# Will this change to a Trainium2 kernel pass its check?

The kernel runs 3 model parts in a row (pythia1b, helium, granmoe) on the 8 cores of one Trainium2 chip. It is written with Tile and Bass and kept as a source tree under src/, which a build step joins into one file. The check builds it, runs it in the instruction-level simulator with the race detector on, and compares the outputs with a reference. The source before the change passes.

## The change

~~~diff
--- a/src/common/exchange.py
+++ b/src/common/exchange.py
@@ -31,6 +31,23 @@
             else:
                 masks = (get_cc_xor_peer_info(arm.logical + r, r).peer_dma_mask for r in range(1, CORES))
                 self.cc.wait_inc(sem, 2 * sum(mask.bit_count() for mask in masks), acquire=[dst[:, :, :, :]])
+    def rounds(self, dsts, src):
+        for dst in dsts:
+            sem = self.cc.sems[self.slot]
+            self.slot += 1
+            inc = self.cc.remote_dma_broadcast_einops(dst[:], src, remote_sem=sem, repeat="R p n -> S p R n")
+            self.cc.wait_inc(sem, inc, acquire=[dst[:]], block_collective=True)
+    def probe(self, order):
+        base = self.slot
+        self.slot += 7
+        for arm in self.k.tc.SwitchCoreId([ENG.Pool], n=ARMS):
+            rank = arm.logical % CORES
+            if rank:
+                peer = get_cc_xor_peer_info(arm.logical, rank)
+                self.cc.remote_sem_update(self.cc.sems[base + rank - 1], pid=peer.peer_pid, routing_id=peer.peer_routing_id, dma_engine_mask=peer.peer_dma_mask)
+            else:
+                for r in order:
+                    self.cc.wait_inc(self.cc.sems[base + r - 1], get_cc_xor_peer_info(arm.logical + r, r).peer_dma_mask.bit_count(), block_collective=True)
     def at_home(self, *engines):
         for arm in self.k.tc.SwitchCoreId(engines, n=ARMS):
             if arm.logical % CORES == 0:
--- a/src/schedule.py
+++ b/src/schedule.py
@@ -1,7 +1,7 @@
 from src.common import rows, setup
 from src.common.exchange import Exchange
 from src.common.kernel import Kernel
-from src.common.names import ACT, ENG
+from src.common.names import ACT, BF, ENG
 from src.common.order import Section, wait
 from src.granmoe import keys, load as granmoe_load, mix as granmoe_mix, norm as granmoe_norm, output, project as granmoe_project
 from src.granmoe import rotation, scores as granmoe_scores
@@ -16,15 +16,17 @@
     k = Kernel(tc, ins, outs)
     setup.place(k)
     k.py, k.he, k.gr = PythiaPlan(k), HeliumPlan(k), GranmoePlan(k)
+    k.rd = [k.arena.place("early", 50176 + 3072 * i, f"rd{i}", [128, 8, 192], BF, (11, 11)) for i in range(3)]
     targets = [*k.py.recv[LATE], *k.py.recv[EARLY], *k.py.y, k.he.last_recv, k.he.recv, k.gr.recv, k.he.rows, k.py.rows[EARLY]]
     with tc.manual_schedule():
-        k.x = Exchange(k, [t[:] for t in targets] + [k.py.late_rows[:, :, :, :]], 15)
+        k.x = Exchange(k, [t[:] for t in targets] + [k.py.late_rows[:, :, :, :]] + [t[:] for t in k.rd], 28)
         first_rows(k)
         attention_and_late_rows(k)
         late_exchange(k)
         helium(k)
         granmoe(k)
         ends(k)
+        k.x.rounds(k.rd, k.gr.part[:])
         k.x.close()
     k.arena.close()
 def first_rows(k):
~~~

## Review

The change adds three broadcast exchanges after ends(k), with a probe method and 28 semaphores instead of 15. The first question, from the hunk in src/common/exchange.py, is how the Exchange class allocates, waits on and closes its semaphores.

~~~text
$ cat -n src/common/exchange.py | sed -n '1,70p'
1	from concourse.replica_groups import get_cc_xor_peer_info
2	from src.common.names import CORES, ENG
3	ALL = [list(range(CORES))]
4	ARMS = 128
5	class Exchange:
6	    def __init__(self, k, targets, slots):
7	        self.k = k
8	        self.guard = k.tc.collective(replica_groups=ALL, shared_outs=targets, sems=slots)
9	        self.cc = self.guard.__enter__()
10	        self.slot = 0
11	    def close(self):
12	        self.guard.__exit__(None, None, None)
13	    def send(self, dst, src, **pattern):
14	        sem = self.cc.sems[self.slot]
15	        self.slot += 1
16	        inc = self.cc.remote_dma_broadcast_einops(dst, src, remote_sem=sem, **pattern)
17	        self.cc.wait_inc(sem, inc, acquire=[dst])
18	    def scatter_parts(self, dst, src):
19	        self.send(dst, src, rearrange="R p S t -> S p R t")
20	    def gather_tiles(self, dst, src):
21	        self.send(dst, src, repeat="R p t -> S p R t")
22	    def send_home(self, dst, src, cols):
23	        sem = self.cc.sems[self.slot]
24	        self.slot += 1
25	        for arm in self.k.tc.SwitchCoreId([ENG.Pool], n=ARMS):
26	            rank = arm.logical % CORES
27	            if rank:
28	                peer = get_cc_xor_peer_info(arm.logical, rank)
29	                for h in range(2):
30	                    self.cc.remote_dma(dst[:, h, rank, cols], src[:, h, 0, cols], remote_sem=sem, pid=peer.peer_pid, routing_id=peer.peer_routing_id, dma_engine_mask=peer.peer_dma_mask)
31	            else:
32	                masks = (get_cc_xor_peer_info(arm.logical + r, r).peer_dma_mask for r in range(1, CORES))
33	                self.cc.wait_inc(sem, 2 * sum(mask.bit_count() for mask in masks), acquire=[dst[:, :, :, :]])
34	    def at_home(self, *engines):
35	        for arm in self.k.tc.SwitchCoreId(engines, n=ARMS):
36	            if arm.logical % CORES == 0:
37	                yield
~~~

Exchange enters one collective with all targets as shared_outs, and each send takes one semaphore with one wait (lines 7-17). Hazards so far: the rd bytes at 50176 shared with another tile, the source k.gr.part overwritten, unwritten or freed, a semaphore count met by other increments, and a block_collective wait that blocks Pool. Starting from the hunk in src/schedule.py, what runs before rounds, and does printed code call probe?

~~~text
$ cat -n src/schedule.py | sed -n '12,91p'
12	from src.pythia1b.config import EARLY, LATE
13	from src.pythia1b.plan import Plan as PythiaPlan
14	EVEN, ODD = range(0, 16, 2), range(1, 16, 2)
15	def run(tc, ins, outs):
16	    k = Kernel(tc, ins, outs)
17	    setup.place(k)
18	    k.py, k.he, k.gr = PythiaPlan(k), HeliumPlan(k), GranmoePlan(k)
19	    targets = [*k.py.recv[LATE], *k.py.recv[EARLY], *k.py.y, k.he.last_recv, k.he.recv, k.gr.recv, k.he.rows, k.py.rows[EARLY]]
20	    with tc.manual_schedule():
21	        k.x = Exchange(k, [t[:] for t in targets] + [k.py.late_rows[:, :, :, :]], 15)
22	        first_rows(k)
23	        attention_and_late_rows(k)
24	        late_exchange(k)
25	        helium(k)
26	        granmoe(k)
27	        ends(k)
28	        k.x.close()
29	    k.arena.close()
30	def first_rows(k):
31	    weights = load.weights(k)
32	    setup.early(k)
33	    with Section(k) as s:
34	        load.rows(k, s)
35	        k.stream.batch(s, k.small[0], k.vectors[0].loads(), k.nc.scalar)
36	        k.stream.batch(s, k.small[1], k.vectors[1].loads() + load.angles(k) + granmoe_load.angles(k), k.nc.sync)
37	        k.stream.run(s, weights)
38	        norm.emit(k, s)
39	    load.residual(k)
40	    project.emit(k)
41	    rotation.emit(k)
42	def attention_and_late_rows(k):
43	    p = k.py
44	    with Section(k) as s:
45	        k.stream.run(s, helium_load.gate_up(k, 0))
46	        scores.emit(k, s)
47	        up.tiles(k, s, LATE, (0, 1, 2))
48	        mix.turn(k, s, LATE)
49	        up.tiles(k, s, LATE, (3,))
50	        mix.values(k, s, LATE)
51	        up.tiles(k, s, LATE, (4,))
52	        mix.turn(k, s, EARLY)
53	        up.tiles(k, s, LATE, (5,))
54	        mix.values(k, s, EARLY)
55	        up.tiles(k, s, LATE, (6, 7))
56	        s.frees(k.mark["scores"], p.q, p.k)
57	    with Section(k) as s:
58	        k.stream.run(s, granmoe_load.cache(k, "v"))
59	        k.stream.run(s, granmoe_load.projections(k))
60	        tables.residual(k, s)
61	    for j, which in enumerate((EVEN, ODD)):
62	        with Section(k) as s:
63	            down.tiles(k, s, LATE, which)
64	        k.x.scatter_parts(p.recv[LATE][j][:], p.part[LATE][j][:])
65	def late_exchange(k):
66	    p = k.py
67	    with Section(k) as s:
68	        up.tiles(k, s, EARLY, (0, 1, 2))
69	        fold.tile(k, s, LATE, 0)
70	    k.x.gather_tiles(p.y[0][:], p.own[LATE][0][:])
71	    with Section(k) as s:
72	        fold.tile(k, s, LATE, 1)
73	    k.x.gather_tiles(p.y[1][:], p.own[LATE][1][:])
74	    with Section(k) as s:
75	        up.tiles(k, s, EARLY, (3, 4))
76	        wait(k.nc.sync, k.mark["hid", EARLY, 4])
77	        k.stream.run(s, helium_load.gate_up(k, 1))
78	        up.tiles(k, s, EARLY, (5, 6, 7))
79	        rows.turn(k, s, p.own[LATE], p.rows[LATE], (0, 1))
80	        k.nc.scalar.preload_act_table(ACT.Sqrt)
81	def helium(k):
82	    with Section(k) as s:
83	        gains = helium_norm.gains(k, s)
84	        gate.emit(k, s, gains, helium_norm.squares(k, s), range(4))
85	    with Section(k) as s:
86	        gate.emit(k, s, None, None, range(4, 7))
87	        keys.pad(k, s)
88	        k.stream.run(s, helium_load.down(k))
89	        k.stream.run(s, granmoe_load.cache(k, "k"))
90	        k.stream.run(s, granmoe_load.output(k))
91	    with Section(k) as s:
~~~

Printed lines 12-91 hold no call of probe, but they break off inside helium; run puts rounds between ends(k) and k.x.close(). The rest of the file follows from the names granmoe and ends in run: what touches k.gr.part, what do ends and granmoe leave unfinished on the engines, and is probe called there?

~~~text
$ cat -n src/schedule.py | sed -n '91,165p'
91	    with Section(k) as s:
92	        helium_down.tiles(k, s, range(8))
93	    k.x.send(k.he.last_recv[:], k.he.last[:], repeat="R p d t -> S p R d t")
94	    with Section(k) as s:
95	        helium_down.tiles(k, s, range(8, 16))
96	        output.zeros(k, s)
97	    k.x.send(k.he.recv[:], k.he.part[:], rearrange="R p (S a) t -> S p R a t")
98	def granmoe(k):
99	    p, he = k.py, k.he
100	    k.x.send_home(p.late_rows, p.rows[LATE], slice(0, 256))
101	    with Section(k) as s:
102	        down.tiles(k, s, EARLY, EVEN)
103	    k.x.scatter_parts(p.recv[EARLY][0][:], p.part[EARLY][0][:])
104	    out = k.outs[0]
105	    rows.store(k, [ENG.SP], [(k.nc.sync, p.rows[LATE][:], out[192:384, 0:256]), (k.nc.sync, p.late_rows[:, :, 1:8], out[192:384, 256:])])
106	    with Section(k) as s:
107	        keys.pairs(k, s, range(12))
108	        down.tiles(k, s, EARLY, ODD[:3])
109	        h, squared = granmoe_norm.rows(k, s)
110	        down.tiles(k, s, EARLY, ODD[3:4])
111	        root = granmoe_norm.root(k, s, squared)
112	        there = granmoe_project.emit(k, s, h, root)
113	        marks = [helium_fold.tile(k, s, 0)]
114	        new = granmoe_project.turn(k, s, there)
115	        marks.append(helium_fold.tile(k, s, 1))
116	        there = granmoe_scores.emit(k, s)
117	        rows.turn(k, s, he.own, he.rows, (0, 1), *marks)
118	        down.tiles(k, s, EARLY, ODD[4:6])
119	    with Section(k) as s:
120	        there = granmoe_mix.turn(k, s, there)
121	        down.tiles(k, s, EARLY, ODD[6:7])
122	        there = granmoe_mix.values(k, s, there, new)
123	        down.tiles(k, s, EARLY, ODD[7:8])
124	    k.x.scatter_parts(p.recv[EARLY][1][:], p.part[EARLY][1][:])
125	    with Section(k) as s:
126	        output.project(k, s, there)
127	    k.x.send(k.gr.recv[:], k.gr.part[:], repeat="R p n -> S p R n")
128	    k.x.send_home(he.rows, he.rows, slice(0, 256))
129	def ends(k):
130	    p = k.py
131	    with Section(k) as s:
132	        fold.tile(k, s, EARLY, 0)
133	    with Section(k) as s:
134	        there = fold.tile(k, s, EARLY, 1)
135	        rows.turn(k, s, p.own[EARLY], p.rows[EARLY], (0, 1), there)
136	    k.x.send_home(p.rows[EARLY], p.rows[EARLY], slice(0, 256))
137	    with Section(k) as s:
138	        output.finish(k, s)
139	    k.nc.scalar.dma_start(out=k.outs[2][:, :], in_=k.gr.rows[:])
140	    rows.store(k, [ENG.SP, ENG.Activation], [(k.nc.sync, k.he.rows[:], k.outs[1][:, :]), (k.nc.scalar, p.rows[EARLY][:], k.outs[0][0:192, :])])
~~~

The rest of src/schedule.py holds no call of probe; line 127 sends k.gr.part with the einops pattern that rounds uses, and line 138 runs output.finish before the new rounds. From those names: who writes k.gr.part, and does output.finish rewrite or release it or k.gr.recv?

~~~text
$ cat -n src/granmoe/output.py | sed -n '1,60p'
1	from src.common import evacuate, fold, matmul, transpose
2	from src.common.names import ALU, P
3	from src.common.order import wait
4	from src.granmoe.config import K, RESIDUAL, ROWS
5	def zeros(k, s):
6	    nc, p = k.nc, k.gr
7	    k.mark["qb0"] = k.dve.up(nc.vector.memset(p.qb[:], 0.0))
8	    k.mark["mix0"] = k.dve.up(nc.vector.memset(p.mix[:], 0.0))
9	    s.frees(k.mark["qb0"], p.qb)
10	    s.frees(k.mark["mix0"], p.mix)
11	def project(k, s, there):
12	    nc, p = k.nc, k.gr
13	    bank = k.banks.next(s)
14	    for d in range(K):
15	        done = matmul.group(k, bank, bank.f[:, ROWS * d:ROWS * (d + 1)], [(p.w_o[:, g, P * d:P * (d + 1)], p.mix[:, g, :]) for g in range(2)], there)
16	    sent = evacuate.copy(k, nc.vector, bank, done, p.part[:], bank.f[:, 0:K * ROWS])
17	    s.frees(done, p.mix, p.w_o)
18	    s.frees(sent, p.part)
19	def finish(k, s):
20	    nc, p = k.nc, k.gr
21	    bank = k.banks.next(s)
22	    done = fold.parts(k, bank, bank.f[:, 0:K * ROWS], [p.recv[:, r, :] for r in range(8)])
23	    wait(nc.vector, done)
24	    summed = bank.f[:, 0:K * ROWS].rearrange("p (c b) -> p c b", c=K)
25	    bank.free = there = k.dve.up(nc.vector.scalar_tensor_tensor(out=p.y2[:], in0=summed, scalar=RESIDUAL, in1=p.y1[:], op0=ALU.mult, op1=ALU.add))
26	    s.frees(done, p.recv)
27	    s.frees(there, p.y1, p.y2)
28	    bank = k.banks.next(s)
29	    turned = transpose.into(k, bank, [(bank.b[0:ROWS, P * c:P * (c + 1)], p.y2[:, c, :]) for c in range(K)], P, there)
30	    there = evacuate.copy(k, nc.vector, bank, turned, p.rows[:], bank.b[0:ROWS, :])
31	    s.frees(turned, p.y2)
32	    s.frees(there, p.rows)
~~~

The three files read so far do not show placement of the rd tiles' neighbours. The diff places rd0 to rd2 in region early from byte 50176 to 59392 with the last argument (11, 11). Which lines of src place tiles, with which offsets and phases, and where are place and close defined?

~~~text
$ grep -rnE 'arena|\.place\(|def place|"early"' src
src/schedule.py:17:    setup.place(k)
src/schedule.py:29:    k.arena.close()
src/common/arena.py:8:    "early": 61440,
src/common/arena.py:19:        self.guard = nc.sbuf_tensor("arena", [128, sum(REGIONS.values())], mybir.dt.uint8)
src/common/arena.py:28:    def place(self, region, at, name, shape, dtype, phases):
src/common/setup.py:4:def place(k):
src/common/setup.py:5:    place = k.arena.place
src/common/vectors.py:8:        place = k.arena.place
src/common/kernel.py:2:from src.common.arena import Arena
src/common/kernel.py:9:        self.arena = Arena(tc.nc)
src/pythia1b/plan.py:5:        a = k.arena.place
src/pythia1b/plan.py:6:        self.w_k = a("early", 0, "w_k", [P, K, 256], BF, (0, 2))
src/pythia1b/plan.py:7:        self.w_q = a("early", 8192, "w_q", [P, K, 256], BF, (0, 2))
src/pythia1b/plan.py:8:        self.w_v = a("early", 16384, "w_v", [P, K, 256], BF, (0, 2))
src/pythia1b/plan.py:9:        self.x = [a("early", 24576 + 4096 * i, f"x{i}", [P, 2048], BF, (0, 1)) for i in range(3)]
src/pythia1b/plan.py:10:        self.xt = a("early", 36864, "xt", [P, K, ROWS], BF, (1, 2))
src/pythia1b/plan.py:11:        self.ha = a("early", 49152, "ha", [P, K, ROWS], BF, (1, 2))
src/pythia1b/plan.py:35:        self.recv[0] = [a(*at, f"recv0{j}", [P, 8, HALF], BF, life) for j, (at, life) in enumerate(((("att", 2304), (7, 11)), (("early", 8192), (10, 11))))]
src/pythia1b/plan.py:38:        self.rows = [a("early", 32768, "rows0", [Q, 2, 8, 256], BF, (10, 11)), a("small", 8448, "rows1", [Q, 2, 1, 256], BF, (6, 11))]
src/granmoe/plan.py:5:        a = k.arena.place
src/granmoe/plan.py:15:        self.kt = a("early", 0, "g_kt", [P, PAIRS, KEYS], BF, (9, 10))
src/granmoe/plan.py:16:        self.y1 = a("early", 14336, "g_y1", [P, K, ROWS], BF, (10, 11))
src/granmoe/plan.py:17:        self.sq = a("early", 14720, "g_sq", [P, K, ROWS], BF, (10, 10))
src/granmoe/plan.py:18:        self.h = a("early", 15104, "g_h", [P, K, ROWS], BF, (10, 10))
src/granmoe/plan.py:19:        self.root = a("early", 15488, "g_root", [P, ROWS], F32, (10, 10))
src/granmoe/plan.py:20:        self.qkv = a("early", 15584, "g_qkv", [P, 2, ROWS], BF, (10, 10))
src/granmoe/plan.py:21:        self.qb = a("early", 15680, "g_qb", [P, PAIRS * 52], BF, (10, 10))
src/granmoe/plan.py:22:        self.vn = a("early", 16928, "g_vn", [ROWS, 64], BF, (10, 10))
src/granmoe/plan.py:23:        self.p = a("early", 17056, "g_p", [48, KEYS], BF, (10, 10))
src/granmoe/plan.py:24:        self.pt = a("early", 17728, "g_pt", [P, 3, 48], BF, (10, 10))
src/granmoe/plan.py:25:        self.mix = a("early", 18016, "g_mix", [P, 2, ROWS], BF, (10, 10))
src/granmoe/plan.py:26:        self.y2 = a("early", 18112, "g_y2", [P, K, ROWS], BF, (11, 11))
src/granmoe/plan.py:27:        self.rows = a("early", 18496, "g_rows", [ROWS, 1024], BF, (11, 11))
src/granmoe/plan.py:28:        self.soft = a("early", 20544, "g_soft", [48, 4], F32, (10, 10))
src/build.py:3:The modules import each other as usual, by full path: "from src.common.arena import place", "from src.common import arena".
src/build.py:181:    def place(name):
src/helium/plan.py:5:        a = k.arena.place
src/helium/plan.py:6:        self.w_gate = [a("early", at, f"w_gate{i}", [P, K, PARTS[i][1]], BF, (3, 8)) for i, at in enumerate((0, 32768))]
src/helium/plan.py:7:        self.w_up = [a("early", at, f"h_w_up{i}", [P, K, PARTS[i][1]], BF, (3, 8)) for i, at in enumerate((16384, 44544))]
src/helium/plan.py:10:        self.g = [a("early", 56320 + 768 * i, f"g{i}", [P, ROWS], F32, (8, 8)) for i in range(2)]
(43 lines in all)
~~~

Lines 16 to 18 of src/granmoe/output.py write p.part by a copy on nc.vector and name it in s.frees; finish names recv, y1, y2 and rows there and leaves part out. The grep put the regions, the early size 61440 and place in src/common/arena.py. What does place do with offsets and phases, and how does Tile order neighbours?

~~~text
$ cat -n src/common/arena.py | sed -n '1,60p'
1	from concourse import mybir
2	from src.common.names import BF, F32
3	REGIONS = {
4	    "const": 2816,
5	    "late": 12288,
6	    "small": 12288,
7	    "mlp": 73728,
8	    "early": 61440,
9	    "hm": 12288,
10	    "att": 14592,
11	    "hid": 6144,
12	    "part": 12288,
13	    "tail": 4864,
14	}
15	class Arena:
16	    def __init__(self, nc):
17	        self.nc = nc
18	        self.base, at = (nc.sbuf_base + 31) // 32 * 32, 0
19	        self.guard = nc.sbuf_tensor("arena", [128, sum(REGIONS.values())], mybir.dt.uint8)
20	        self.guard.__enter__()
21	        self.start = {}
22	        for name, size in REGIONS.items():
23	            self.start[name] = at
24	            at += size
25	        self.placed = []
26	    def close(self):
27	        self.guard.__exit__(None, None, None)
28	    def place(self, region, at, name, shape, dtype, phases):
29	        size = {BF: 2, F32: 4}[dtype]
30	        for n in shape[1:]:
31	            size *= n
32	        assert at % 32 == 0 and at + size <= REGIONS[region], (name, at, size, REGIONS[region])
33	        lo = self.start[region] + at
34	        for other, a, b, life in self.placed:
35	            if lo < b and a < lo + size:
36	                assert phases[0] > life[1] or life[0] > phases[1], f"{name} {phases} meets {other} {life}"
37	        self.placed.append((name, lo, lo + size, phases))
38	        return self.nc.alloc_sbuf_tensor_at(name, shape, dtype, offset=self.base + lo)
~~~

The grep for arena showed that the plans use a short name a for place and omitted some placements as its pattern looked for quoted early. Which tiles of the granmoe and helium plans lie where, with which phases, in particular g_part, he.recv, he.rows, and anything in early from 50176 to 59392?

~~~text
$ grep -rnE '=.*\ba\(|ROWS =|place\("|K =|PART' src/helium/plan.py
2:from src.helium.config import FF, K, PARTS, ROWS
6:        self.w_gate = [a("early", at, f"w_gate{i}", [P, K, PARTS[i][1]], BF, (3, 8)) for i, at in enumerate((0, 32768))]
7:        self.w_up = [a("early", at, f"h_w_up{i}", [P, K, PARTS[i][1]], BF, (3, 8)) for i, at in enumerate((16384, 44544))]
8:        self.w_down = [a("mlp", 8192 * (1 + i), f"h_w_down{i}", [P, 2, 2048], BF, (8, 9)) for i in range(3)]
10:        self.g = [a("early", 56320 + 768 * i, f"g{i}", [P, ROWS], F32, (8, 8)) for i in range(2)]
11:        self.u = [a("early", 57856 + 768 * i, f"u{i}", [P, ROWS], F32, (8, 8)) for i in range(2)]
12:        self.root = a("early", 59392, "root", [P, ROWS], F32, (8, 8))
13:        self.sq = [a("hm", 9216 + 1536 * i, f"sq{i}", [P, 4, ROWS], BF, (8, 8)) for i in range(2)]
14:        self.h = [a("part", 6144 + 3072 * j, f"h{j}", [P, 8, ROWS], BF, (8, 8)) for j in range(2)]
15:        self.hid = [a("hid", 384 * f, f"h_hid{f}", [P, ROWS], BF, (8, 9)) for f in range(len(FF))]
16:        self.part = a("part", 6144, "h_part", [P, 16, ROWS], BF, (9, 10))
17:        self.recv = a("late", 0, "h_recv", [P, 8, 2, ROWS], BF, (9, 11))
18:        self.last = a("small", 11520, "last_part", [P, 8, 24], BF, (9, 10))
19:        self.last_recv = a("small", 0, "last_recv", [P, 8, 8, 24], BF, (0, 10))
20:        self.own = [a("small", 7680 + 384 * j, f"h_own{j}", [P, ROWS], BF, (10, 11)) for j in range(2)]
21:        self.rows = a("early", 24576, "h_rows", [96, 2, 8, 256], BF, (10, 11))
~~~

The same question for the granmoe side, from the name k.gr.part in the diff: at which region, offset and phases does src/granmoe/plan.py place part and recv, and do the phases of part reach phase 11, where the new broadcasts read it?

~~~text
$ cat -n src/granmoe/plan.py | sed -n '1,35p'
1	from src.common.names import BF, F32, P
2	from src.granmoe.config import K, KEYS, PAIRS, ROWS
3	class Plan:
4	    def __init__(self, k):
5	        a = k.arena.place
6	        self.w_q = a("tail", 0, "g_w_q", [P, K, P], BF, (0, 10))
7	        self.w_kv = a("tail", 2048, "g_w_kv", [P, K, P], BF, (0, 10))
8	        self.rot = a("tail", 4096, "g_rot", [P, 3, P], BF, (0, 10))
9	        self.sel = a("hid", 0, "g_sel", [P, 2, P], BF, (0, 2))
10	        self.swp = a("hid", 512, "g_swp", [P, 2, P], BF, (0, 2))
11	        self.angles = a("hid", 1024, "g_angles", [P, 2, 32], BF, (0, 2))
12	        self.w_o = a("mlp", 36864, "g_w_o", [P, 2, 1024], BF, (8, 10))
13	        self.keys = [a("hm", 3072 * j, f"g_keys{j}", [P, 24, 64], BF, (8, 9)) for j in range(3)]
14	        self.v = [a("att", 5376 + 3072 * j, f"g_v{j}", [P, 24, 64], BF, (5, 10)) for j in range(3)]
15	        self.kt = a("early", 0, "g_kt", [P, PAIRS, KEYS], BF, (9, 10))
16	        self.y1 = a("early", 14336, "g_y1", [P, K, ROWS], BF, (10, 11))
17	        self.sq = a("early", 14720, "g_sq", [P, K, ROWS], BF, (10, 10))
18	        self.h = a("early", 15104, "g_h", [P, K, ROWS], BF, (10, 10))
19	        self.root = a("early", 15488, "g_root", [P, ROWS], F32, (10, 10))
20	        self.qkv = a("early", 15584, "g_qkv", [P, 2, ROWS], BF, (10, 10))
21	        self.qb = a("early", 15680, "g_qb", [P, PAIRS * 52], BF, (10, 10))
22	        self.vn = a("early", 16928, "g_vn", [ROWS, 64], BF, (10, 10))
23	        self.p = a("early", 17056, "g_p", [48, KEYS], BF, (10, 10))
24	        self.pt = a("early", 17728, "g_pt", [P, 3, 48], BF, (10, 10))
25	        self.mix = a("early", 18016, "g_mix", [P, 2, ROWS], BF, (10, 10))
26	        self.y2 = a("early", 18112, "g_y2", [P, K, ROWS], BF, (11, 11))
27	        self.rows = a("early", 18496, "g_rows", [ROWS, 1024], BF, (11, 11))
28	        self.soft = a("early", 20544, "g_soft", [48, 4], F32, (10, 10))
29	        self.part = a("small", 11904, "g_part", [P, 192], BF, (10, 11))
30	        self.recv = a("small", 3072, "g_recv", [P, 8, 192], BF, (0, 11))
~~~

place asserts size and disjoint phases (lines 32-36), so a printed or unprinted neighbour of rd in an overlapping phase would stop the build; g_part is in small with phases 10 to 11. Open: what block_collective and acquire do, how many semaphores a collective may take, and what its exit does. In which library files are wait_inc and collective defined?

~~~text
$ grep -rnE 'block_collective|def wait_inc|def collective\b|def collective\(|def remote_dma_broadcast_einops|shared_outs|class .*Collective' lib/concourse
(library or docs, not printed)
~~~

The grep pointed to lib/concourse/tile.py 603-806 for the context and wait_inc, and to lib/concourse/open_sends.py 656, which names executed Pool waits. From block_collective=True in the diff: does such a wait hold later sends, what must an ordinary wait with acquire do, and what limit applies to what was sent without an executed wait?

~~~text
$ cat -n lib/concourse/tile.py | sed -n '640,719p'
(library or docs, not printed)
~~~

The class text is asked for with the line before; this look follows wait_inc itself. Does an ordinary wait order a later send, such as rd0 behind the wait on k.gr.recv, and does anything keep a fast core from writing into bytes 50176 to 59392 of a slow one?

~~~text
$ cat -n lib/concourse/tile.py | sed -n '738,817p'
(library or docs, not printed)
~~~

The grep showed a message at lib/concourse/open_sends.py 656 that asks for an executed Pool wait. Which condition raises it, and is it a bound on sends or descriptors that three further broadcasts of k.gr.part could pass?

~~~text
$ cat -n lib/concourse/open_sends.py | sed -n '600,675p'
(library or docs, not printed)
~~~

wait_inc (lines 745-755) says that a wait on a slot that is not a kept semaphore by default executes nothing itself and a block_collective wait holds this collective's later sends on Pool; the open_sends.py refusal concerns sends with a local_sem, which rounds lacks. Still open: the cap on slots, collective exit, and the unread fold and norm code. Does the changed kernel pass the check?

## Verdict

1. The change places rd0-rd2, raises slots from 15 to 28, and after ends broadcasts k.gr.part three times, each with an executed Pool wait. run and the rest of schedule.py show no call of probe.
2. Memory: arena.py 32-36 asserts bounds and disjoint lives. The rd tiles end at 50176 + 3*3072 = 59392, below 61440. helium w_up1, g and u end in phase 8.
3. Heaviest risk: a fast core writes rd while a slow peer still reads helium bytes. The ordinary wait on k.gr.recv executes nothing, and rd0 reads and writes none of k.gr.recv, so it does not hold rd0. What likely does is data: k.gr.part comes from mix (output.py 15-16), likely fed by last_recv, which every peer sends at schedule.py 93, after its gate and first down tiles. The norm and down code was not read, so this is likely, not closed.
4. Source: output.py 16 writes part before line 127 sends it; finish (19-32) does not write it, and granmoe/plan.py 29 gives it phases 10-11.
5. Semaphores: each round takes its own slot, like send (exchange.py 13-17).
6. Deadlock: each core sends a round before waiting for it, and the waits of send_home execute nothing, so peers likely reach every round.
7. REBASE refusal: it counts sends on local_sem; rounds passes none.
8. Open, weighed as small: the cap on 28 slots and the collective's exit with unused slots.

Forecast: passes.

## The check

~~~text
tile_stack_pythia1b_helium_granmoe.py: 48 modules, 1329 lines
Relative error of output 0 in the simulator: 4.121e-03
Relative error of output 1 in the simulator: 4.894e-03
Relative error of output 2 in the simulator: 5.016e-03
1 passed
~~~

## What the pass rests on

The check passed with three correct outputs, so the change opened no failure it can see; that does not say which guard did it. Each round takes its own slot in the diff, which keeps the increments of rd1 out of the wait for rd0. Named at lines 718 and 783 of lib/concourse/tile.py: would settled_slots or _not_settled refuse a shared slot at the build?

~~~text
$ grep -rnE 'settled_slots|def _not_settled|settled' lib/concourse/tile.py
(library or docs, not printed)
~~~

settled_slots fills inside settled() alone in the lines that the grep printed from lib/concourse/tile.py, and the printed exchange.py text does not call settled, so that test likely does not refuse a shared slot. Does the race detector report the three rounds when they count on one semaphore?

In rounds each broadcast takes its own semaphore, because self.slot advances once per destination. That keeps the count for rd0 free of the increments of rd1. Without the advance all three rounds count on one semaphore. A fast core that has passed its wait for rd0 sends rd1, and a slower core can reach its rd0 total with that increment while another core's rd0 data is still missing. Nothing orders the two increments, so the race detector should name a semaphore race.

~~~diff
--- a/src/common/exchange.py
+++ b/src/common/exchange.py
@@ -34,7 +34,6 @@
     def rounds(self, dsts, src):
         for dst in dsts:
             sem = self.cc.sems[self.slot]
-            self.slot += 1
             inc = self.cc.remote_dma_broadcast_einops(dst[:], src, remote_sem=sem, repeat="R p n -> S p R n")
             self.cc.wait_inc(sem, inc, acquire=[dst[:]], block_collective=True)
     def probe(self, order):
~~~

Semaphore race: the race detector stops the run with SemaphoreRace on the one semaphore that the three rounds share, at the Pool wait in rounds of src/common/exchange.py.

~~~text
tile_stack_pythia1b_helium_granmoe.py: 48 modules, 1328 lines
E   concourse.bass_interp.WorkerRaceCondition: Worker process crashed during simulation: 1 (exit code 1), 2 (exit code 1), 3 (exit code 1), 4 (exit code 1), 5 (exit code 1), 6 (exit code 1), 7 (exit code 1), 8 (exit code 1)
E   Worker 1 raised bass_rust.SemaphoreRace: core 4 (I-3423) increments semaphore 130:collective_12_88 from 18 to 20 and is ordered neither after Pool (I-3423)'s wait for it >= 16 nor after core 0 (I-3421) (incremented it to 2), core 4 (I-3421) (incremented it to 4), core 6 (I-3421) (incremented it to 6), core 7 (I-3421) (incremented it to 8), core 2 (I-3421) (incremented it to 10), core 5 (I-3421) (incremented it to 12), core 3 (I-3421) (incremented it to 14), core 1 (I-3421) (incremented it to 16), which that wait counted: on hardware it may land first and be what that wait saw instead.
E   (The other workers' errors are in this exception's `raised`, and on stderr.)
1 failed
~~~

## Why

In src/common/exchange.py, rounds takes a new slot for each of rd0, rd1 and rd2, so each Pool wait counts the increments of one round alone. The changed kernel passed with all three outputs compared. With only the advance of self.slot removed, worker 1 raised SemaphoreRace: core 4's increment of semaphore 130 from 18 to 20 was ordered neither after Pool's wait for 16 nor after the eight increments which that wait counted. The separate slots thus kept that race out. The runs do not isolate what keeps a fast core's rd broadcasts off the bytes that helium's h_w_up1, g and u used on a slower core. In these runs, broadcasts with a semaphore each passed, and three successive broadcasts counted on one semaphore raced.

Read before the verdict: src/common/exchange.py:1-70, src/schedule.py:12-91, src/schedule.py:91-165, src/granmoe/output.py:1-60, src/common/arena.py:1-60, src/granmoe/plan.py:1-35, lib/concourse/tile.py:640-719, lib/concourse/tile.py:738-817, lib/concourse/open_sends.py:600-675.
